# Will this change to a Trainium2 kernel pass its check?

The kernel runs 3 model parts in a row (unet, mamba780, pythia1b) on the 8 cores of one Trainium2 chip. It is written with Tile and Bass and kept as a source tree under src/, which a build step joins into one file. The check builds it, runs it in the instruction-level simulator with the race detector on, and compares the outputs with a reference. The source before the change passes.

## The change

~~~diff
--- a/src/mamba/ssd.py
+++ b/src/mamba/ssd.py
@@ -29,6 +29,17 @@
     g.tensor_tensor(heads(m["vdt"][:, b]), heads(m["vT"][:, b]), wide(m["dt"][:, b]), ALU.mult).then_inc(s.pool)
     proj.skip(kit, b, slice(0, 384), 0, 6)
     return n._replace(pool=n.pool + 2)
+def decays(kit, n, i):
+    s, b = kit.s, ORDER[i]
+    kit.nc.tensor.wait_ge(s.act, n.act)
+    kit.nc.tensor.wait_ge(s.dve, n.dve)
+    proj.decays(kit, DECAY[i], b)
+    kit.nc.scalar.wait_ge(s.dve, n.dve)
+    proj.fades(kit, n, b, (1, 2), DECAY[i])
+    return n._replace(pe=n.pe + 2, act=n.act + 6)
+def links(kit, n, i, act):
+    proj.links(kit, ORDER[i], i % 2, act - 6)
+    return n._replace(dve=n.dve + 6)
 def quadratic(kit, n, i, values_at, links_at):
     nc, m, s = kit.nc, kit.m, kit.s
     pe, b = nc.tensor, ORDER[i]
@@ -42,11 +53,12 @@
     mm.then_inc(s.pe)
     if b:
         pe.matmul(kit.ps[BEFORE[i]][:, 0:384], m["uS"][:, 4, 128 * b : 128 * b + 128], m["H"][:, b - 1], start=True, stop=True).then_inc(s.pe)
-def gated(kit, n, i, groups):
+    return n._replace(pe=n.pe + (2 if b else 1))
+def gated(kit, n, i, group):
     v, m, s = kit.nc.vector, kit.m, kit.s
     b = ORDER[i]
     inside = kit.ps[INSIDE[i]][:, 0:384]
-    v.wait_ge(s.pe, groups[-1])
+    v.wait_ge(s.pe, group)
     if b:
         v.tensor_tensor(heads(m["t1"]), heads(kit.ps[BEFORE[i]][:, 0:384]), wide(m["elr"][:, b]), ALU.mult).then_inc(s.dve)
         v.wait_ge(s.dve, n.dve + 1)
@@ -56,24 +68,13 @@
     else:
         v.tensor_tensor(m["yb"], inside, m["sz"][:, b], ALU.mult).then_inc(s.dve)
     return n._replace(dve=n.dve + (3 if b else 1))
-def chunk(kit, n, i, values_at):
+def turned(kit, n, i, gated_at):
     nc, m, s = kit.nc, kit.m, kit.s
     pe, v, g, b = nc.tensor, nc.vector, nc.gpsimd, ORDER[i]
-    if i:
-        pe.wait_ge(s.act, n.act)
-        pe.wait_ge(s.dve, n.dve)
-        proj.decays(kit, DECAY[i], b)
-        kit.nc.scalar.wait_ge(s.dve, n.dve)
-        proj.fades(kit, n, b, (1, 2), DECAY[i])
-        proj.links(kit, b, i % 2, n.act)
-        n = n._replace(pe=n.pe + 2, act=n.act + 6, dve=n.dve + 6)
-    quadratic(kit, n, i, values_at, n.dve)
-    groups = [n.pe + 1, n.pe + 2] if b else [n.pe + 1]
-    n = gated(kit, n, i, groups)._replace(pe=groups[-1])
     ys = m["ys"][:, i]
-    nc.scalar.wait_ge(s.dve, n.dve)
+    nc.scalar.wait_ge(s.dve, gated_at)
     nc.scalar.activation(m["t1"], m["yb"], ACT.Square, accum_out=ys[:, 384:386].bitcast(F32)).then_inc(s.act)
-    pe.wait_ge(s.dve, n.dve)
+    pe.wait_ge(s.dve, gated_at)
     ps = kit.psb(TURNED[i])
     for k in range(3):
         mm = pe.transpose(ps[:, 128 * k : 128 * k + 128], m["yb"][:, k::3], m["identb"])
@@ -87,4 +88,11 @@
     g.wait_ge(s.dve, n.dve + 3)
     exchange.send(kit, LANE[b], m[f"Y{b}"].bitcast(F32), ys[:, 0:386].bitcast(F32))
     return n._replace(pe=n.pe + 1, act=n.act + 1, dve=n.dve + 3, sent=n.sent + 16)
+def chunk(kit, n, i, values_at):
+    if i:
+        n = decays(kit, n, i)
+        n = links(kit, n, i, n.act)
+    n = quadratic(kit, n, i, values_at, n.dve)
+    n = gated(kit, n, i, n.pe)
+    return turned(kit, n, i, n.dve)
 
--- a/src/pythia/attn.py
+++ b/src/pythia/attn.py
@@ -58,10 +58,10 @@
         mm = pe.matmul(kit.ps[6][0:32, 256:257], m["prod"][:, e], m["onesf"][:, 0:1], start=e == 0, stop=e == 1)
     mm.then_inc(s.pe)
     return n._replace(pe=n.pe + 1)
-def turn(kit, n):
+def turn(kit, n, scored):
     nc, m, s = kit.nc, kit.m, kit.s
     v = nc.vector
-    v.wait_ge(s.pe, n.pe)
+    v.wait_ge(s.pe, scored)
     v.tensor_copy(m["s32"][:, FIRST:], kit.ps[5][:, FIRST:32]).then_inc(s.dve)
     nc.tensor.wait_ge(s.dve, n.dve + 1)
     nc.tensor.transpose(kit.ps[6][0:32, 0:128], m["s32"], m["identf"]).then_inc(s.pe)
@@ -72,7 +72,7 @@
 def softmax(kit, n):
     nc, m, s = kit.nc, kit.m, kit.s
     v, sx, p = nc.vector, m["sx"], m["pr"][:, 0:129]
-    v.wait_ge(s.dve, n.dve)
+    v.wait_ge(s.dve, n.dve - 1)
     v.tensor_reduce(sx[:, 0:1], m["sall"][:, 0:129], AX.X, ALU.max, negate=True).then_inc(s.dve)
     v.wait_ge(s.dve, n.dve + 1)
     v.tensor_scalar_mul(sx[:, 1:2], sx[:, 0:1], 0.0625).then_inc(s.dve)
--- a/src/pythia/block.py
+++ b/src/pythia/block.py
@@ -1,17 +1,26 @@
 from src.mamba import out, ssd
 from src.pythia import attn, ffn, final, norm
 def project(kit, n):
-    ready = n.dve + 24
-    n = norm.run(kit, n)
+    ready, decayed = n.dve + 24, []
+    def decays(kit, n):
+        decayed.append(ssd.decays(kit, n, 2))
+        return decayed[0]
+    n = norm.run(kit, n, decays)
+    n = ssd.links(kit, n, 2, decayed[0].act)
     n = attn.project(kit, n, ready)
     return ffn.up(kit, n, ready + 16), n
 def attend(kit, n, qkv, values):
     up = n
+    n = ssd.quadratic(kit, n, 2, values, qkv.dve)
+    inside = n.pe
     n = attn.combine(kit, n, qkv.act, qkv.dve)
     combined = n.dve
-    n = ssd.chunk(kit, n, 2, values)
+    n = ssd.gated(kit, n, 2, inside)
+    gated = n.dve
     n = attn.scores(kit, n, combined)
-    n = attn.turn(kit, n)
+    scored = n.pe
+    n = ssd.turned(kit, n, 2, gated)
+    n = attn.turn(kit, n, scored)
     n = ffn.hidden(kit, n, up.act, up.dve)
     hid = n.act - 1
     n = attn.softmax(kit, n)
@@ -19,8 +28,8 @@
     ffn.down(kit, hid)
     n = attn.weighted(kit, n)
     n = attn.values(kit, n, n.dve)
-    mixed = n.dve
+    n = ffn.attended(kit, n, n.dve)
+    n = final.send(kit, n)
     n = out.run(kit, n, 1, 0)
-    n = ffn.attended(kit, n, mixed)
-    return final.run(kit, n)
+    return final.finish(kit, n)
 
--- a/src/pythia/final.py
+++ b/src/pythia/final.py
@@ -1,12 +1,15 @@
 from src.common import exchange
 from src.common.kit import ALU
 from src.pythia.config import FIRST
-def run(kit, n):
-    nc, m, s = kit.nc, kit.m, kit.s
-    v, pe, g = nc.vector, nc.tensor, nc.gpsimd
+def send(kit, n):
+    g, m, s = kit.nc.gpsimd, kit.m, kit.s
     g.wait_ge(s.credit[0], 48)
     g.wait_ge(s.dve, n.dve)
     exchange.send(kit, 0, m["GP"], m["part"].rearrange("p c t -> p (c t)"))
+    return n._replace(sent=n.sent + 16)
+def finish(kit, n):
+    nc, m, s = kit.nc, kit.m, kit.s
+    v, pe = nc.vector, nc.tensor
     ps = kit.ps[5][:, 0:384].rearrange("p (c t) -> p c t", c=16)
     for lo, hi in ((0, 12), (12, 16)):
         pe.matmul(ps[:, lo:hi], m["identb"], m["xs"][:, lo % 12 : lo % 12 + hi - lo, FIRST:], start=lo == 0, stop=False)
@@ -25,5 +28,5 @@
     v.tensor_copy(m["orow"][:, 0:1024], kit.psb(6)[0:24]).then_inc(s.dve)
     nc.scalar.wait_ge(s.pe, n.pe + 3)
     nc.scalar.copy(m["orow"][:, 1024:2048], kit.psb(0)[0:24]).then_inc(s.act)
-    return n._replace(pe=n.pe + 3, act=n.act + 1, dve=n.dve + 2, sent=n.sent + 16)
+    return n._replace(pe=n.pe + 3, act=n.act + 1, dve=n.dve + 2)
 
--- a/src/pythia/norm.py
+++ b/src/pythia/norm.py
@@ -1,4 +1,5 @@
 from src.common import params
+from src.common import pe as pe_warm
 from src.common.kit import ALU
 from src.pythia.config import BA, BD, BM, BO, EPS, GA, GM
 from src.pythia.weights import PARAM_LOADS
@@ -14,7 +15,7 @@
     nc.vector.wait_ge(s.dve, n.dve + 1)
     nc.vector.tensor_tensor(m["bsum"], m["pp"][:, BO : BO + 16], m["pp"][:, BD : BD + 16], ALU.add).then_inc(s.dve)
     return n._replace(pe=n.pe + 1, dve=n.dve + 2)
-def run(kit, n):
+def run(kit, n, between):
     nc, m, s = kit.nc, kit.m, kit.s
     v, pe = nc.vector, nc.tensor
     x, st = m["Z2"].rearrange("p r c -> p (r c)")[R], m["lst"][R]
@@ -28,6 +29,7 @@
     mm.then_inc(s.pe)
     nc.scalar.wait_ge(s.pe, n.pe + 1)
     nc.scalar.copy(m["xs"], raw.rearrange("p (t k) -> p t k", k=32)).then_inc(s.act)
+    then = between(kit, n._replace(pe=n.pe + 1, act=n.act + 1))
     for i in range(3):
         v.bn_stats(st[:, 6 * i : 6 * i + 6], x[:, 512 * i : 512 * i + 512]).then_inc(s.dve)
     v.wait_ge(s.dve, n.dve + 1)
@@ -45,10 +47,11 @@
             pe.wait_ge(s.pool, n.pool + 1)
         else:
             pe.wait_ge(s.dve, n.dve + 5)
+        pe_warm.warm(kit, 5, 6)
         mm = pe.matmul(rows[:, i], st[:, col : col + 1].to_broadcast([32, 128]), m["identf"][R, R], start=True, stop=True)
     mm.then_inc(s.pe)
     v.wait_ge(s.act, n.act + 1)
-    v.wait_ge(s.pe, n.pe + 2)
+    v.wait_ge(s.pe, then.pe + 1)
     v.tensor_tensor(m["xh"], m["xs"], rows[:, 0:1].to_broadcast([128, 12, 32]), ALU.subtract).then_inc(s.dve)
     v.wait_ge(s.dve, n.dve + 7)
     v.tensor_tensor(m["xh"], m["xh"], rows[:, 1:2].to_broadcast([128, 12, 32]), ALU.mult).then_inc(s.dve)
@@ -57,5 +60,6 @@
         for t in range(16):
             g, b = (m["pp"][:, i + t : i + t + 1] for i in (gain, shift))
             v.tensor_scalar(m[name][:, t], m["xh"][:, t % 12], g, b, ALU.mult, ALU.add).then_inc(s.dve)
-    return n._replace(pe=n.pe + 2, act=n.act + 1, dve=n.dve + 40, pool=n.pool + 1)
+    pe_warm.warm(kit, 5, 8)
+    return then._replace(pe=then.pe + 1, dve=n.dve + 40, pool=n.pool + 1)
 
--- a/src/unet/weights.py
+++ b/src/unet/weights.py
@@ -1,16 +1,20 @@
 from concourse import bass
 from src.common import stream
 from src.unet.config import C1, C2, HEAD_PARAMS, PARAMS, ROWS, WK, WQ, WV, X
+def row(kit, name):
+    vec = kit.ins["unet_" + name]
+    return vec if len(vec.shape) == 2 else vec.unsqueeze(0)
 def begin(kit):
-    nc, m, ins, q = kit.nc, kit.m, kit.ins, kit.nc.scalar
-    stream.issue(kit, X, [(m["xo"], ins["unet_x"].rearrange("(b p) c -> p b c", p=128))])
-    row = lambda name: ins["unet_" + name] if len(ins["unet_" + name].shape) == 2 else ins["unet_" + name].unsqueeze(0)
+    m = kit.m
+    stream.issue(kit, X, [(m["xo"], kit.ins["unet_x"].rearrange("(b p) c -> p b c", p=128))])
     for i, name in enumerate(PARAMS):
-        q.dma_start(out=m["urow"][i : i + 1], in_=row(name)).then_inc(kit.s.par[0], 16)
+        kit.nc.scalar.dma_start(out=m["urow"][i : i + 1], in_=row(kit, name)).then_inc(kit.s.par[0], 16)
+def biases(kit):
+    q, m = kit.nc.sync, kit.m
     for name, dst, i in ROWS:
-        q.dma_start(out=m[dst][i : i + 1], in_=row(name)).then_inc(kit.s.par[1], 16)
+        q.dma_start(out=m[dst][i : i + 1], in_=row(kit, name)).then_inc(kit.s.par[1], 16)
     for i, name in enumerate(HEAD_PARAMS):
-        vec = ins["unet_" + name].rearrange("(t k) -> t k", k=128)
+        vec = kit.ins["unet_" + name].rearrange("(t k) -> t k", k=128)
         q.dma_start(out=m["hrow"][10 * i : 10 * i + 10], in_=vec).then_inc(kit.s.par[1], 16)
 def conv(kit, name, at):
     dst, loads = kit.m[name], []
@@ -22,6 +26,7 @@
 def convs(kit):
     begin(kit)
     conv(kit, "c1", C1)
+    biases(kit)
     for lane in range(3):
         stream.hold(kit, kit.s.recv[lane], 32)
     conv(kit, "c2", C2)
~~~

## Review

The diff moves Mamba chunk work into pythia norm and attention, splits final.run, and moves bias loads to the sync queue. Which files does src/ hold?

~~~text
$ wc -l src/*
    1 src/NAME
  206 src/build.py
   23 src/common/arena.py
   49 src/common/consts.py
   11 src/common/exchange.py
   36 src/common/groupnorm.py
   35 src/common/kit.py
    6 src/common/params.py
    4 src/common/pe.py
   13 src/common/stream.py
   10 src/main.py
   22 src/mamba/block.py
   14 src/mamba/config.py
   33 src/mamba/handover.py
   35 src/mamba/out.py
   62 src/mamba/plan.py
   67 src/mamba/prenorm.py
  209 src/mamba/proj.py
   89 src/mamba/ssd.py
   39 src/mamba/weights.py
  112 src/pythia/attn.py
   25 src/pythia/block.py
   21 src/pythia/cache.py
   20 src/pythia/config.py
   68 src/pythia/ffn.py
   28 src/pythia/final.py
   60 src/pythia/norm.py
   44 src/pythia/plan.py
   27 src/pythia/weights.py
   77 src/schedule.py
  170 src/unet/attn.py
   17 src/unet/config.py
  109 src/unet/conv.py
   75 src/unet/intake.py
   47 src/unet/output.py
   41 src/unet/plan.py
   43 src/unet/share.py
   43 src/unet/weights.py
 1991 total
~~~

The listing shows 38 files, with src/mamba/ssd.py at 89 lines and src/schedule.py at 77. What order of phases does src/schedule.py set, and which counts does it pass to the pythia block?

~~~text
$ cat -n src/schedule.py | sed -n '1,77p'
1	from src.common import consts, exchange, pe, stream
2	from src.common.kit import N
3	from src.mamba import block, handover, out, prenorm, proj
4	from src.mamba import plan as mamba_plan
5	from src.mamba import weights as mamba_weights
6	from src.pythia import block as pythia_block
7	from src.pythia import cache, norm
8	from src.pythia import plan as pythia_plan
9	from src.pythia import weights as pythia_weights
10	from src.pythia.config import END, OUT, V
11	from src.unet import attn, conv, intake, output, weights
12	from src.unet import plan as unet_plan
13	GRANTS = 8
14	ROWS = [*consts.ROWS, *unet_plan.ROWS, *mamba_plan.ROWS, *pythia_plan.ROWS]
15	def early_loads(kit):
16	    recv = kit.s.recv
17	    weights.convs(kit)
18	    stream.hold(kit, recv[2], 64)
19	    weights.projections(kit, "kq")
20	    stream.hold(kit, recv[2], 112)
21	    weights.projections(kit, "v")
22	    at = mamba_weights.run(kit)
23	    pythia_weights.cache(kit, "pK", at)
24	    stream.hold(kit, recv[5], 48)
25	    pythia_weights.cache(kit, "pV", V)
26	    pythia_weights.first(kit)
27	def unet(kit, n):
28	    n = consts.build(kit, n)
29	    early_loads(kit)
30	    n = intake.run(kit, n)
31	    n = conv.first(kit, n, mamba_weights.params)
32	    n = conv.second(kit, n, pythia_weights.parameters)
33	    n = attn.run(kit, n)
34	    n = cache.turn(kit, n, range(3), (2, 6))
35	    n = output.run(kit, n)
36	    return cache.turn(kit, n, range(3, 6), (2, 6))
37	def settle(kit, n):
38	    g, s = kit.nc.gpsimd, kit.s
39	    for lane, count in ((6, 64), (5, 64), (7, 16), (0, 128)):
40	        g.wait_ge(s.recv[lane], count)
41	    g.wait_ge(s.sent, n.sent)
42	    g.wait_ge(s.gone, 16 * GRANTS)
43	    for i in range(8):
44	        g.wait_ge(s.ring[i], 16 * ((END - 1 - i) // 8 + 1))
45	    g.sem_inc(s.settled, 1)
46	def run(kit):
47	    s, m, done = kit.s, kit.m, {}
48	    with kit.tc.tile_critical(name="all", done=done):
49	        n = unet(kit, N())
50	        turned = n.pe
51	        n = norm.setup(kit, n, 4)
52	        n = prenorm.setup(kit, n)
53	        pe.warm(kit, 1, 20)
54	        n = block.project(kit, n)
55	        stream.hold(kit, s.pe, turned)
56	        at = pythia_weights.rest(kit, "pwo", OUT)
57	        at = pythia_weights.rest(kit, "pdB", at)
58	        for name, group in (("pdA", 8), ("pdC", 17)):
59	            stream.hold(kit, s.pe, n.pe - proj.PE_END + group)
60	            at = pythia_weights.rest(kit, name, at)
61	        n = block.scan(kit, n)
62	        values = n.pool - 4
63	        rows = n
64	        n, qkv = pythia_block.project(kit, n)
65	        stream.hold(kit, s.pe, qkv.pe)
66	        pythia_weights.rest(kit, "pdD", at)
67	        n = pythia_block.attend(kit, n, qkv, values)
68	        settle(kit, n)
69	        done[s.act, rows.act] = [m["y0n"]]
70	        done[s.pool, rows.pool] = [m["y0n"]]
71	        done[s.act, n.act] = done[s.dve, n.dve] = [m["orow"]]
72	        done[s.pool, n.pool] = []
73	        done[s.settled, 1] = [ap for name, ap in m.items() if name not in ("y0n", "orow")] + kit.ps
74	    handover.store(kit)
75	    for b in range(3):
76	        out.store(kit, b)
77	    kit.nc.sync.dma_start(out=kit.outs[2], in_=m["orow"])
~~~

In the diff, src/mamba/ssd.py has decays, links and turned taken out of chunk; quadratic and gated were separate functions already. Which banks, tiles and waits does the file use before the change?

~~~text
$ cat -n src/mamba/ssd.py | sed -n '1,80p'
1	from src.common import exchange
2	from src.common.arena import F32
3	from src.common.kit import ACT, ALU
4	from src.mamba import proj
5	from src.mamba.config import ORDER
6	LANE = {2: 3, 0: 4, 1: 2}
7	INSIDE, BEFORE, DECAY, TURNED = (0, 5, 0), (3, None, 3), (None, (1, 2), (1, 2)), (4, 4, 7)
8	def wide(col):
9	    return col.unsqueeze(2).to_broadcast([128, 6, 64])
10	def heads(ap):
11	    return ap.rearrange("p (h e) -> p h e", h=6)
12	def states(kit, n):
13	    nc, m, s = kit.nc, kit.m, kit.s
14	    v = nc.vector
15	    nc.tensor.wait_ge(s.act, n.act)
16	    nc.tensor.wait_ge(s.dve, n.dve)
17	    for b in range(2):
18	        mm = nc.tensor.matmul(kit.ps[6 + b][:, 0:384], m["pn"][:, b], m["vde"][:, b], start=True, stop=True)
19	    mm.then_inc(s.pe)
20	    v.wait_ge(s.pe, n.pe + 1)
21	    v.tensor_tensor(heads(m["t1"]), heads(kit.ps[6][:, 0:384]), wide(m["ec"][:, 1]), ALU.mult).then_inc(s.dve)
22	    v.wait_ge(s.dve, n.dve + 1)
23	    v.tensor_tensor(m["H"][:, 1], m["t1"], kit.ps[7][:, 0:384], ALU.add).then_inc(s.dve)
24	    nc.scalar.wait_ge(s.dve, n.dve + 1)
25	    nc.scalar.copy(m["H"][:, 0], kit.ps[6][:, 0:384]).then_inc(s.act)
26	    return n._replace(pe=n.pe + 1, act=n.act + 1, dve=n.dve + 2)
27	def values(kit, n, b):
28	    g, m, s = kit.nc.gpsimd, kit.m, kit.s
29	    g.tensor_tensor(heads(m["vdt"][:, b]), heads(m["vT"][:, b]), wide(m["dt"][:, b]), ALU.mult).then_inc(s.pool)
30	    proj.skip(kit, b, slice(0, 384), 0, 6)
31	    return n._replace(pool=n.pool + 2)
32	def quadratic(kit, n, i, values_at, links_at):
33	    nc, m, s = kit.nc, kit.m, kit.s
34	    pe, b = nc.tensor, ORDER[i]
35	    inside = kit.ps[INSIDE[i]][:, 0:384]
36	    pe.wait_ge(s.pool, values_at)
37	    pe.wait_ge(s.dve, links_at)
38	    pe.matmul(inside, m["identb"], m["vs"][:, b], start=True, stop=False)
39	    for h in range(6):
40	        part = slice(64 * h, 64 * h + 64)
41	        mm = pe.matmul(inside[:, part], m["lk"][:, i % 2, h], m["vdt"][:, b, part], start=False, stop=h == 5)
42	    mm.then_inc(s.pe)
43	    if b:
44	        pe.matmul(kit.ps[BEFORE[i]][:, 0:384], m["uS"][:, 4, 128 * b : 128 * b + 128], m["H"][:, b - 1], start=True, stop=True).then_inc(s.pe)
45	def gated(kit, n, i, groups):
46	    v, m, s = kit.nc.vector, kit.m, kit.s
47	    b = ORDER[i]
48	    inside = kit.ps[INSIDE[i]][:, 0:384]
49	    v.wait_ge(s.pe, groups[-1])
50	    if b:
51	        v.tensor_tensor(heads(m["t1"]), heads(kit.ps[BEFORE[i]][:, 0:384]), wide(m["elr"][:, b]), ALU.mult).then_inc(s.dve)
52	        v.wait_ge(s.dve, n.dve + 1)
53	        v.tensor_tensor(m["t1"], m["t1"], inside, ALU.add).then_inc(s.dve)
54	        v.wait_ge(s.dve, n.dve + 2)
55	        v.tensor_tensor(m["yb"], m["t1"], m["sz"][:, b], ALU.mult).then_inc(s.dve)
56	    else:
57	        v.tensor_tensor(m["yb"], inside, m["sz"][:, b], ALU.mult).then_inc(s.dve)
58	    return n._replace(dve=n.dve + (3 if b else 1))
59	def chunk(kit, n, i, values_at):
60	    nc, m, s = kit.nc, kit.m, kit.s
61	    pe, v, g, b = nc.tensor, nc.vector, nc.gpsimd, ORDER[i]
62	    if i:
63	        pe.wait_ge(s.act, n.act)
64	        pe.wait_ge(s.dve, n.dve)
65	        proj.decays(kit, DECAY[i], b)
66	        kit.nc.scalar.wait_ge(s.dve, n.dve)
67	        proj.fades(kit, n, b, (1, 2), DECAY[i])
68	        proj.links(kit, b, i % 2, n.act)
69	        n = n._replace(pe=n.pe + 2, act=n.act + 6, dve=n.dve + 6)
70	    quadratic(kit, n, i, values_at, n.dve)
71	    groups = [n.pe + 1, n.pe + 2] if b else [n.pe + 1]
72	    n = gated(kit, n, i, groups)._replace(pe=groups[-1])
73	    ys = m["ys"][:, i]
74	    nc.scalar.wait_ge(s.dve, n.dve)
75	    nc.scalar.activation(m["t1"], m["yb"], ACT.Square, accum_out=ys[:, 384:386].bitcast(F32)).then_inc(s.act)
76	    pe.wait_ge(s.dve, n.dve)
77	    ps = kit.psb(TURNED[i])
78	    for k in range(3):
79	        mm = pe.transpose(ps[:, 128 * k : 128 * k + 128], m["yb"][:, k::3], m["identb"])
80	    mm.then_inc(s.pe)
~~~

src/schedule.py line 64 calls pythia_block.project with n after block.scan, and line 65 holds a stream on s.pe at qkv.pe; ssd.py line 7 names the PSUM banks of chunk 2. What do the pythia block's project and attend order before the change?

~~~text
$ cat -n src/pythia/block.py | sed -n '1,25p'
1	from src.mamba import out, ssd
2	from src.pythia import attn, ffn, final, norm
3	def project(kit, n):
4	    ready = n.dve + 24
5	    n = norm.run(kit, n)
6	    n = attn.project(kit, n, ready)
7	    return ffn.up(kit, n, ready + 16), n
8	def attend(kit, n, qkv, values):
9	    up = n
10	    n = attn.combine(kit, n, qkv.act, qkv.dve)
11	    combined = n.dve
12	    n = ssd.chunk(kit, n, 2, values)
13	    n = attn.scores(kit, n, combined)
14	    n = attn.turn(kit, n)
15	    n = ffn.hidden(kit, n, up.act, up.dve)
16	    hid = n.act - 1
17	    n = attn.softmax(kit, n)
18	    n = out.run(kit, n, 0, 0)
19	    ffn.down(kit, hid)
20	    n = attn.weighted(kit, n)
21	    n = attn.values(kit, n, n.dve)
22	    mixed = n.dve
23	    n = out.run(kit, n, 1, 0)
24	    n = ffn.attended(kit, n, mixed)
25	    return final.run(kit, n)
~~~

pythia/block.py showed norm.run, attn.project and ffn.up in project, and combine, chunk 2, scores, turn in attend. The decays inserted into norm.run come from ssd.decays, which calls proj.decays and proj.fades. Which PSUM banks, tiles and increments do proj.fades and proj.links touch?

~~~text
$ cat -n src/mamba/proj.py | sed -n '110,189p'
110	    silu_gate(1)
111	    dve(5)
112	    a.activation(m["dl"], m["dx"], ACT.Abs).then_inc(s.act)
113	    a.wait_ge(s.act, n.act + 7)
114	    a.activation(m["dl"], m["dl"], ACT.Exp, scale=-1.0).then_inc(s.act)
115	    a.wait_ge(s.act, n.act + 8)
116	    a.activation(m["dl"], m["dl"], ACT.Ln, bias=1.0).then_inc(s.act)
117	    pe(10)
118	    a.copy(m["gT"].rearrange("p b t -> p (b t)"), kit.ps[7][:, 0:384]).then_inc(s.act)
119	    pe(11)
120	    a.copy(m["pn"].rearrange("p b c -> p (b c)"), kit.psb(5)[:, 0:256]).then_inc(s.act)
121	    flat = lambda name: m[name].rearrange("p b h -> p (b h)")
122	    dve(15)
123	    a.activation(flat("ec"), kit.ps[6][:, 32:50], ACT.Exp).then_inc(s.act)
124	    a.activation(flat("elr"), flat("lr"), ACT.Exp).then_inc(s.act)
125	    a.activation(flat("dte"), flat("dte"), ACT.Exp).then_inc(s.act)
126	    fades(kit, n, 2, (15, 16), (3, 4))
127	    silu_conv(14, 2, 0)
128	    silu_conv(18, 1, 1)
129	    by_position(19, 2, 0)
130	    silu_conv(20, 5, 2)
131	    by_position(21, 1, 1)
132	    by_position(22, 5, 2)
133	def fades(kit, n, b, groups, banks):
134	    a, m, s = kit.nc.scalar, kit.m, kit.s
135	    for i in range(2):
136	        a.wait_ge(s.pe, n.pe + groups[i])
137	        for h in range(3):
138	            bias = m["nlr"][:, b, 3 * i + h : 3 * i + h + 1]
139	            a.activation(m["fd"][:, 3 * i + h], kit.ps[banks[i]][:, 128 * h : 128 * h + 128], ACT.Exp, bias=bias).then_inc(s.act)
140	def links(kit, b, slot, act):
141	    v, m, s = kit.nc.vector, kit.m, kit.s
142	    for h in range(6):
143	        v.wait_ge(s.act, act + 1 + h)
144	        v.tensor_tensor(m["lk"][:, slot, h], m["fd"][:, h], m["gT"][:, b], ALU.mult).then_inc(s.dve)
145	def run_dve(kit, n):
146	    nc, m, s = kit.nc, kit.m, kit.s
147	    v = nc.vector
148	    pe, act = (lambda k: v.wait_ge(s.pe, n.pe + k)), (lambda k: v.wait_ge(s.act, n.act + k))
149	    def scaled(group, bank, k):
150	        pe(group)
151	        v.tensor_tensor(m["up"][:, k, 3:387], kit.ps[bank][:, 0:384], m["rbc"], ALU.mult).then_inc(s.dve)
152	    def step(b):
153	        pe(Z_PE[b])
154	        v.scalar_tensor_tensor(m["dx"][:, b], kit.ps[Z_BANK[b]][:, 384:390], m["rst"][:, b : b + 1], m["dtb"], ALU.mult, ALU.add).then_inc(s.dve)
155	    def factors(k, bank, group):
156	        pe(group)
157	        for b, dst, f in ((0, m["vde"][:, 0], "dte"), (1, m["vde"][:, 1], "dte"), (2, m["vdt"][:, 2], "dt")):
158	            out = dst[:, 128 * k : 128 * k + 128].rearrange("p (h e) -> p h e", h=2)
159	            val = kit.psb(bank)[:, 128 * b : 128 * b + 128].rearrange("p (h e) -> p h e", h=2)
160	            v.tensor_tensor(out, val, m[f][:, b, 2 * k : 2 * k + 2].unsqueeze(2).to_broadcast([128, 2, 64]), ALU.mult).then_inc(s.dve)
161	    act(1)
162	    scaled(1, 0, 3)
163	    step(2)
164	    scaled(3, 1, 4)
165	    step(0)
166	    step(1)
167	    act(9)
168	    v.scalar_tensor_tensor(m["dt"], m["dx"], 0.0, m["dl"], ALU.max, ALU.add).then_inc(s.dve)
169	    v.wait_ge(s.dve, n.dve + 6)
170	    v.tensor_tensor(m["dA"], m["dt"], m["aneg"].unsqueeze(1).to_broadcast([128, 3, 6]), ALU.mult).then_inc(s.dve)
171	    scaled(9, 0, 0)
172	    flat = lambda name: m[name].rearrange("p b h -> p (b h)")
173	    v.wait_ge(s.dve, n.dve + 7)
174	    v.tensor_copy(m["dAb"][:, 0], flat("dA")).then_inc(s.dve)
175	    v.wait_ge(s.dve, n.dve + 9)
176	    v.tensor_tensor(flat("dx"), flat("dA"), m["dAb"][:, 0], ALU.subtract).then_inc(s.dve)
177	    v.wait_ge(s.dve, n.dve + 10)
178	    v.tensor_copy(m["dAb"][:, 1], flat("dx")).then_inc(s.dve)
179	    scaled(12, 1, 1)
180	    pe(13)
181	    v.tensor_copy(flat("lr"), kit.ps[6][:, 0:18]).then_inc(s.dve)
182	    v.tensor_scalar_mul(flat("nlr"), kit.ps[6][:, 0:18], -1.0).then_inc(s.dve)
183	    v.wait_ge(s.dve, n.dve + 13)
184	    v.tensor_tensor(flat("dte"), kit.ps[6][:, 32:50], flat("lr"), ALU.subtract).then_inc(s.dve)
185	    act(14)
186	    v.tensor_tensor(m["dte"], m["dte"], m["dt"], ALU.mult).then_inc(s.dve)
187	    links(kit, 2, 0, n.act + 14)
188	    scaled(17, 0, 2)
189	    v.wait_ge(s.dve, n.dve + 16)
~~~

The change also moves attention waits (turn on scored, softmax on one DVE count less). Which banks, tiles and counts do the attention functions in src/pythia/attn.py use?

~~~text
$ cat -n src/pythia/attn.py | sed -n '1,78p'
1	from src.common.kit import ACT, ALU, AX
2	from src.pythia.config import FIRST, QKV, V
3	from src.pythia.weights import PARAM_LOADS
4	def project(kit, n, ready):
5	    nc, m, s = kit.nc, kit.m, kit.s
6	    v, pe = nc.vector, nc.tensor
7	    halves = ((kit.ps[5], 0, 512), (kit.ps[6][:, 0:256], 512, 768))
8	    for load in range(QKV, QKV + 3):
9	        pe.wait_ge(s.ring[load % 8], 16 * (load // 8 + 1))
10	    pe.wait_ge(s.par[4], 16 * PARAM_LOADS)
11	    for t in range(16):
12	        pe.wait_ge(s.dve, ready - 15 + t)
13	        g = slice(32 * (t % 4), 32 * (t % 4) + 32)
14	        for ps, a, b in halves:
15	            pe.matmul(ps[g], m["hA"][:, t], m["pqkv"][:, t, a:b], start=t < 4, stop=t >= 12 and t % 4 != 0)
16	    for ps, a, b in halves:
17	        mm = pe.matmul(ps[0:32], m["ones"][0:1, 0:32], m["brow"][:, a:b], start=False, stop=True)
18	    mm.then_inc(s.pe)
19	    qk = kit.ps[5].rearrange("p (i e) -> p i e", i=2)
20	    lo, hi = qk[:, :, 0:32], qk[:, :, 32:64]
21	    cos, sin = (m["cs"][:, i : i + 1].to_broadcast([128, 2, 32]) for i in range(2))
22	    v.wait_ge(s.pe, n.pe + 1)
23	    for i, (a, b) in enumerate(((lo, cos), (hi, sin), (hi, cos), (lo, sin))):
24	        v.tensor_tensor(m["rt"][:, i], a, b, ALU.mult).then_inc(s.dve)
25	    v.tensor_copy(m["qkvp"][:, 0:2, 64:256], qk[:, :, 64:256]).then_inc(s.dve)
26	    v.wait_ge(s.dve, n.dve + 4)
27	    v.tensor_tensor(m["qkvp"][:, 0:2, 0:32], m["rt"][:, 0], m["rt"][:, 1], ALU.subtract).then_inc(s.dve)
28	    v.tensor_tensor(m["qkvp"][:, 0:2, 32:64], m["rt"][:, 2], m["rt"][:, 3], ALU.add).then_inc(s.dve)
29	    nc.scalar.wait_ge(s.pe, n.pe + 1)
30	    nc.scalar.copy(m["qkvp"][:, 2], kit.ps[6][:, 0:256]).then_inc(s.act)
31	    return n._replace(pe=n.pe + 1, act=n.act + 1, dve=n.dve + 7)
32	def combine(kit, n, act, dve):
33	    nc, m, s = kit.nc, kit.m, kit.s
34	    v = nc.vector
35	    flat, ps = m["qkvp"].rearrange("p k e -> p (k e)"), kit.ps[4][:, 0:192]
36	    nc.tensor.wait_ge(s.act, act)
37	    nc.tensor.wait_ge(s.dve, dve)
38	    for i in range(6):
39	        mm = nc.tensor.matmul(ps[:, 32 * i : 32 * i + 32], flat[:, 128 * i : 128 * i + 128], m["sel4b"], start=True, stop=True)
40	    mm.then_inc(s.pe)
41	    v.wait_ge(s.pe, n.pe + 1)
42	    v.tensor_copy(m["qT"], ps[:, 0:64].rearrange("p (e t) -> p e t", e=2)).then_inc(s.dve)
43	    v.tensor_copy(m["qkvT"].rearrange("p k t -> p (k t)"), ps).then_inc(s.dve)
44	    v.memset(m["s32"], 0.0).then_inc(s.dve)
45	    v.wait_ge(s.dve, n.dve + 2)
46	    v.tensor_tensor(m["prod"], m["qkvT"][:, 0:2], m["qkvT"][:, 2:4], ALU.mult).then_inc(s.dve)
47	    return n._replace(pe=n.pe + 1, dve=n.dve + 4)
48	def scores(kit, n, dve):
49	    nc, m, s = kit.nc, kit.m, kit.s
50	    pe, out = nc.tensor, kit.ps[5][:, 0:32]
51	    pe.wait_ge(s.dve, dve - 3)
52	    for b in range(24):
53	        t = FIRST + b
54	        for e in range(2):
55	            pe.matmul(out[:, t : t + 1], m["KT"][:, b, e], m["qT"][:, e, t : t + 1], start=e == 0, stop=e == 1)
56	    pe.wait_ge(s.dve, dve)
57	    for e in range(2):
58	        mm = pe.matmul(kit.ps[6][0:32, 256:257], m["prod"][:, e], m["onesf"][:, 0:1], start=e == 0, stop=e == 1)
59	    mm.then_inc(s.pe)
60	    return n._replace(pe=n.pe + 1)
61	def turn(kit, n):
62	    nc, m, s = kit.nc, kit.m, kit.s
63	    v = nc.vector
64	    v.wait_ge(s.pe, n.pe)
65	    v.tensor_copy(m["s32"][:, FIRST:], kit.ps[5][:, FIRST:32]).then_inc(s.dve)
66	    nc.tensor.wait_ge(s.dve, n.dve + 1)
67	    nc.tensor.transpose(kit.ps[6][0:32, 0:128], m["s32"], m["identf"]).then_inc(s.pe)
68	    v.wait_ge(s.pe, n.pe + 1)
69	    v.tensor_copy(m["sall"][:, 0:128], kit.ps[6][0:32, 0:128]).then_inc(s.dve)
70	    v.tensor_copy(m["sall"][:, 128:129], kit.ps[6][0:32, 256:257]).then_inc(s.dve)
71	    return n._replace(pe=n.pe + 1, dve=n.dve + 3)
72	def softmax(kit, n):
73	    nc, m, s = kit.nc, kit.m, kit.s
74	    v, sx, p = nc.vector, m["sx"], m["pr"][:, 0:129]
75	    v.wait_ge(s.dve, n.dve)
76	    v.tensor_reduce(sx[:, 0:1], m["sall"][:, 0:129], AX.X, ALU.max, negate=True).then_inc(s.dve)
77	    v.wait_ge(s.dve, n.dve + 1)
78	    v.tensor_scalar_mul(sx[:, 1:2], sx[:, 0:1], 0.0625).then_inc(s.dve)
~~~

In proj.fades, proj.links and attn.py up to line 78, counts on ACT and DVE can be followed. Which banks, waits and DVE increments do ffn.up, hidden, down and attended contain, so that softmax's lowered count can be judged?

~~~text
$ cat -n src/pythia/ffn.py | sed -n '1,68p'
1	from src.common.kit import ACT, ALU
2	from src.pythia.config import BU, DOWN, FIRST, OUT, UP
3	BANKS = (1, 2, 3, 7)
4	def up(kit, n, ready):
5	    nc, m, s = kit.nc, kit.m, kit.s
6	    pe = nc.tensor
7	    for load in range(UP, UP + 4):
8	        pe.wait_ge(s.ring[load % 8], 16 * (load // 8 + 1))
9	    for t in range(16):
10	        pe.wait_ge(s.dve, ready - 15 + t)
11	        g = slice(32 * (t % 4), 32 * (t % 4) + 32)
12	        for i in range(2):
13	            mm = pe.matmul(kit.ps[(3, 7)[i]][g], m["hM"][:, t], m["pup"][:, t, 512 * i : 512 * i + 512], start=t < 4, stop=t >= 12)
14	    mm.then_inc(s.pe)
15	    nc.vector.wait_ge(s.pe, n.pe + 1)
16	    nc.vector.tensor_copy(m["upS"][:, 0:512], kit.ps[3]).then_inc(s.dve)
17	    nc.scalar.wait_ge(s.pe, n.pe + 1)
18	    nc.scalar.copy(m["upS"][:, 512:1024], kit.ps[7]).then_inc(s.act)
19	    return n._replace(pe=n.pe + 1, act=n.act + 1, dve=n.dve + 1)
20	def hidden(kit, n, act, dve):
21	    nc, m, s = kit.nc, kit.m, kit.s
22	    ps = kit.ps[1][:, 0:256]
23	    nc.tensor.wait_ge(s.act, act)
24	    nc.tensor.wait_ge(s.dve, dve)
25	    for k in range(8):
26	        mm = nc.tensor.matmul(ps[:, 32 * k : 32 * k + 32], m["upS"][:, 128 * k : 128 * k + 128], m["sel4b"], start=True, stop=True)
27	    mm.then_inc(s.pe)
28	    bias = m["pp"][:, BU : BU + 8].unsqueeze(2).to_broadcast([128, 8, 32])
29	    nc.vector.wait_ge(s.pe, n.pe + 1)
30	    nc.vector.tensor_tensor(m["pre"], ps.rearrange("p (k t) -> p k t", k=8), bias, ALU.add).then_inc(s.dve)
31	    nc.scalar.wait_ge(s.dve, n.dve + 1)
32	    nc.scalar.activation(m["hid"], m["pre"], ACT.Gelu_apprx_tanh).then_inc(s.act)
33	    nc.scalar.activation(m["sx"][:, 4:5], m["mhalf"][0:32], ACT.Exp).then_inc(s.act)
34	    return n._replace(pe=n.pe + 1, act=n.act + 2, dve=n.dve + 1)
35	def product(kit, i, lhs, rhs, last):
36	    g = slice(32 * (i % 4), 32 * (i % 4) + 32)
37	    for k, bank in enumerate(BANKS):
38	        mm = kit.nc.tensor.matmul(kit.ps[bank][g], lhs, rhs[:, 512 * k : 512 * k + 512], start=i < 4, stop=last)
39	    return mm
40	def down(kit, act):
41	    pe, m, s = kit.nc.tensor, kit.m, kit.s
42	    for load in range(DOWN, DOWN + 4):
43	        pe.wait_ge(s.ring[load % 8], 16 * (load // 8 + 1))
44	    pe.wait_ge(s.act, act)
45	    rows = [m[name][:, k] for name, count in (("pdA", 2), ("pdB", 1), ("pdC", 2), ("pdD", 3)) for k in range(count)]
46	    for k in range(8):
47	        product(kit, k, m["hid"][:, k], rows[k], k in (6, 7))
48	def attended(kit, n, dve):
49	    nc, m, s = kit.nc, kit.m, kit.s
50	    pe = nc.tensor
51	    pe.wait_ge(s.ring[OUT % 8], 16 * (OUT // 8 + 1))
52	    pe.wait_ge(s.dve, dve)
53	    for e in range(2):
54	        mm = product(kit, 8 + e, m["mixT"][:, e], m["pwo"][:, e], True)
55	    mm.then_inc(s.pe)
56	    for k, bank in enumerate(BANKS):
57	        out = m["dsb"][:, 512 * k : 512 * k + 512]
58	        engine = (nc.vector, nc.scalar)[k % 2]
59	        engine.wait_ge(s.pe, n.pe + 1)
60	        (nc.scalar.copy(out, kit.ps[bank]).then_inc(s.act) if k % 2 else nc.vector.tensor_copy(out, kit.ps[bank]).then_inc(s.dve))
61	    for c in range(16):
62	        if c % 4 == 0:
63	            pe.wait_ge(*((s.act, n.act + c // 8 + 1) if c // 4 % 2 else (s.dve, n.dve + c // 8 + 1)))
64	        mm = pe.matmul(kit.ps[4][:, 32 * c : 32 * c + 32], m["dsb"][:, 128 * c : 128 * c + 128], m["sel4b"], start=True, stop=True)
65	    mm.then_inc(s.pe)
66	    nc.vector.wait_ge(s.pe, n.pe + 2)
67	    nc.vector.tensor_copy(m["part"], kit.ps[4].rearrange("p (c t) -> p c t", c=16)[:, :, FIRST:]).then_inc(s.dve)
68	    return n._replace(pe=n.pe + 2, act=n.act + 2, dve=n.dve + 3)
~~~

ffn.up lines 13 to 18 fill banks 3 and 7, read by DVE at qkv.dve+1 and ACT; in the changed quadratic PE waits on s.pool for values_at and on s.dve for qkv.dve, and in turned on s.dve for gated_at. Hazards: lost waits on banks 3 and 7, fd and lk memory shared earlier, lane 0 order. The bank question depends on the chunk order. Which block has index 2 in ORDER, and where are the names fd, lk, upS, hA, hM and urow, hrow placed in the plans?

~~~text
$ grep -rnE 'ORDER|"(fd|lk|xs|hA|hM|xh|rt|qkvp|urow|hrow|upS|GP|part|gT|nlr|dAb|pup|pqkv|prod|s32|sall|lst|Z2|pp|dsb|yb|t1)"[,:]' src
src/mamba/config.py:13:ORDER = (2, 0, 1)
src/mamba/plan.py:18:    ("t1", D + 33088, (128, 384), F32, M_SSD, P_AT),
src/mamba/plan.py:19:    ("yb", D + 34624, (128, 384), BF16, M_SSD, P_AT),
src/mamba/plan.py:38:    ("nlr", S + 864, (128, 3, 6), F32, M_PROJ, P_AT),
src/mamba/plan.py:42:    ("dAb", C, (128, 2, 18), BF16, M_PROJ, P_AT),
src/mamba/plan.py:47:    ("fd", S + 8224, (128, 6, 128), BF16, M_PROJ, P_AT),
src/mamba/plan.py:48:    ("lk", 47136, (128, 2, 6, 128), BF16, M_PROJ, P_AT),
src/mamba/plan.py:51:    ("gT", V + 2048, (128, 3, 128), BF16, M_SSD, P_AT),
src/mamba/plan.py:59:    ("Z2", 27648, (128, 8, 192), BF16, M_OUT, P_END),
src/mamba/ssd.py:5:from src.mamba.config import ORDER
src/mamba/ssd.py:34:    pe, b = nc.tensor, ORDER[i]
src/mamba/ssd.py:47:    b = ORDER[i]
src/mamba/ssd.py:61:    pe, v, g, b = nc.tensor, nc.vector, nc.gpsimd, ORDER[i]
src/pythia/norm.py:56:    for name, gain, shift in (("hA", GA, BA), ("hM", GM, BM)):
src/pythia/plan.py:7:    ("pqkv", 110720, (128, 16, 768), BF16, U_IN, P_QKV),
src/pythia/plan.py:8:    ("pup", 135296, (128, 16, 1024), BF16, U_IN, P_FF),
src/pythia/plan.py:18:    ("pp", C + 1920, (128, 112), F32, U_O, P_END),
src/pythia/plan.py:19:    ("xh", 3072, (128, 12, 32), F32, P_LN, P_LN),
src/pythia/plan.py:20:    ("xs", 192704, (128, 12, 32), BF16, P_LN, P_END),
src/pythia/plan.py:21:    ("hA", 68800, (128, 16, 32), BF16, P_LN, P_QKV),
src/pythia/plan.py:22:    ("hM", 69824, (128, 16, 32), BF16, P_LN, P_FF),
src/pythia/plan.py:23:    ("lst", 211968, (128, 32), F32, P_LN, P_LN),
src/pythia/plan.py:24:    ("qkvp", 199616, (128, 3, 256), BF16, P_QKV, P_QKV),
src/pythia/plan.py:25:    ("rt", 59392, (128, 4, 2, 32), F32, P_QKV, P_QKV),
src/pythia/plan.py:27:    ("s32", 4736, (128, 32), F32, P_QKV, P_AT),
src/pythia/plan.py:28:    ("prod", 4864, (128, 2, 32), F32, P_QKV, P_AT),
src/pythia/plan.py:33:    ("sall", 70848, (32, 132), F32, P_AT, P_AT),
src/pythia/plan.py:35:    ("upS", T, (128, 1024), BF16, P_QKV, P_FF),
src/pythia/plan.py:36:    ("dsb", T + 2048, (128, 2048), BF16, P_FF, P_FF),
src/pythia/plan.py:39:    ("part", 59392, (128, 16, 24), BF16, P_END, P_END),
src/pythia/plan.py:43:    ("GP", 33792, (128, 8, 384), BF16, P_LN, P_END),
src/unet/plan.py:21:    ("urow", E + 7008, (6, 160), BF16, U_IN, U_IN),
src/unet/plan.py:25:    ("hrow", E + 8288, (30, 128), BF16, U_IN, U_IN),
~~~

The counts that enter pythia project depend on block.scan. What runs between chunk 1 and the entry to norm.run?

~~~text
$ cat -n src/mamba/block.py | sed -n '1,22p'
1	from src.common import exchange
2	from src.mamba import handover, out, prenorm, proj, ssd
3	def project(kit, n):
4	    xg_at = n.dve + 2
5	    n = prenorm.run(kit, n)
6	    return proj.run(kit, n, xg_at)
7	def scan(kit, n):
8	    m, s, g = kit.m, kit.s, kit.nc.gpsimd
9	    n = ssd.states(kit, n)
10	    n = ssd.chunk(kit, n, 0, n.pool)
11	    n = ssd.values(kit, n, 0)
12	    first = n.pool
13	    n = handover.block(kit, n, 2, (1, 2))
14	    n = ssd.chunk(kit, n, 1, first)
15	    n = out.run(kit, n, 2, 7)
16	    n = ssd.values(kit, n, 1)
17	    for b in (0, 1, 3):
18	        n = handover.block(kit, n, b, (1, 2))
19	    g.wait_ge(s.act, n.act)
20	    exchange.grant(kit, 3, [m["Z0"], m["Z1"]])
21	    exchange.grant(kit, 0, [m["GP"]])
22	    return n
~~~

Whether the simulator reports an unordered pair in PSUM is open. Which lines in docs/ describe the race detector?

~~~text
$ grep -rnE 'race detect|data race|happens.before|races? (is|are)|unordered' docs
(library or docs, not printed)
~~~

The grep pointed to docs memories/02-psum.md lines 189 and 206. block.py lines 10 to 18 put chunks 0 and 1, out.run of block 2 and the handover on banks 1 and 2 ahead of norm. Which accesses to one bank does the page call a conflict?

~~~text
$ cat -n docs/trainium-docs/memories/02-psum.md | sed -n '183,212p'
(library or docs, not printed)
~~~

The handover blocks on banks 1 and 2 precede the decays that the change moves into norm.run. Which engine reads those banks, and do the returned counts cover it?

~~~text
$ cat -n src/mamba/handover.py | sed -n '1,33p'
1	from concourse import bass
2	from src.mamba.config import COLS
3	def block(kit, n, b, banks):
4	    nc, m, s = kit.nc, kit.m, kit.s
5	    a, g = nc.scalar, nc.gpsimd
6	    y = m["y0n"][:, b, 0:1280].rearrange("p (r x) -> p r x", x=160)
7	    nc.tensor.wait_ge(s.act, n.act)
8	    nc.tensor.wait_ge(s.dve, n.dve)
9	    if b == 3:
10	        nc.tensor.wait_ge(s.recv[6], 48)
11	    for half in range(2):
12	        for k in range(5):
13	            out = kit.psb(banks[half])[:, 128 * k : 128 * k + 128]
14	            mm = nc.tensor.transpose(out, m["G0"][:, 5 * half + k, 128 * b : 128 * b + 128], m["identb"])
15	        mm.then_inc(s.pe)
16	    first, second = (kit.psb(i)[:, 0:640].rearrange("p (t k) -> p t k", k=128) for i in banks)
17	    a.wait_ge(s.pe, n.pe + 1)
18	    a.copy(y[:, 0:5, 0:128], first).then_inc(s.act)
19	    a.wait_ge(s.pe, n.pe + 2)
20	    a.copy(y[:, 5:8, 0:128], second[:, 0:3]).then_inc(s.act)
21	    for i in range(2):
22	        a.copy(y[:, :, 128 + 16 * i : 144 + 16 * i], second[:, 3 + i].rearrange("p (r k) -> p r k", r=8)).then_inc(s.act)
23	    n = n._replace(pe=n.pe + 2, act=n.act + 4)
24	    if b == 3:
25	        return n
26	    g.wait_ge(s.act, n.act)
27	    g.tensor_copy(m["y0n"][:, b, 1280:1536], m["y0n"][:, b, 0:256]).then_inc(s.pool)
28	    g.wait_ge(s.pool, n.pool + 1)
29	    g.tensor_copy(m["xres"][:, b], m["y0n"][:, b, bass.ds(kit.core["gpsimd"] * COLS, COLS)]).then_inc(s.pool)
30	    return n._replace(pool=n.pool + 2)
31	def store(kit):
32	    out = kit.outs[0].rearrange("(b p) c -> p b c", p=128)
33	    kit.nc.sync.dma_start(out=out, in_=kit.m["y0n"][:, :, 0:1280])
~~~

02-psum.md says unordered accesses by two engines to one bank and quadrant are reported. Does the check report a conflict on bank 3 or 7?

## Verdict

1. The change puts ssd.quadratic before attn.combine with links_at = qkv.dve, and in ssd.turned PE waits on gated_at alone before its transposes.
2. ffn.up fills banks 3 and 7 (ffn.py 13). DVE copies bank 3 at qkv.dve+1 (16), ACT copies bank 7 at qkv.act+1 (18); block.py 7 returns qkv before these increments.
3. Before, chunk made PE wait for n.act and n.dve, taken after ffn.up (ssd.py 63-64), so both copies had ended.
4. Now quadratic writes bank 3 (BEFORE[2], ORDER[2] = 1) after waits on values_at and qkv.dve; the copy is one DVE count later. Nothing orders them. This weighs most and likely fires first.
5. Bank 7 (TURNED[2]) is open likewise: combine waits qkv.act, one short; gated waits on PE and DVE, not ACT.
6. Banks 1 and 2: handover reads them with ACT, and decays wait n.act. The ACT count matches: decays add 6. fd and lk keep their lifetimes (src/mamba/plan.py 47-48).
7. softmax: hidden adds one DVE count, so n.dve-1 still covers sall.
8. The lane 0 grant precedes norm (src/mamba/block.py 21), and part is copied before its send; no blocking seen.
9. The detector reports accesses by two engines to the same bank and quadrant that nothing orders: data race.

Forecast: data race.

## The check

~~~text
tile_stack_unet_mamba780_pythia1b.py: 36 modules, 1851 lines
E   concourse.bass_interp.WorkerRaceCondition: Worker process crashed during simulation: 1 (exit code 1), 2 (exit code 1), 3 (exit code 1), 4 (exit code 1), 5 (exit code 1), 6 (exit code 1), 7 (exit code 1), 8 (exit code 1)
E   Worker 1 raised bass_rust.PsumBankConflict: PSUM bank conflict (core 0): PE WRITE(bank3) and the earlier DVE READ(bank3) both use PSUM bank 3, partitions 0-31, and nothing orders them: the earlier instruction is DVE instruction #310 and engine PE is only synchronized with DVE instructions through #309. Two engines may not access one 2048-byte PSUM bank within the same 32-partition quadrant at the same time, reads included and whether or not their bytes overlap (here partitions 0-127 on DVE and 0-127 on PE): the bank is one single-ported RAM per partition and the hardware does not arbitrate. On trn2 the NEFF runs to completion and NRT reports TRAINIUM_NC_ERROR_TYPE_PSUM_COLLISION (NRT_EXEC_COMPLETED_WITH_ERR, code 1004), a colliding read can return corrupted data and a colliding Activation or DVE write is mostly dropped; measured for every pairing of a PE write, an Activation read or write and a DVE read or write in one block, clean across quadrants and across banks. Order the two with a semaphore wait, or put them on different banks. (neuron-cc's scheduler fences such pairs, in a
E   Prior Instruction I-2485 : DVE TensorCopy wait:S[pe_at]>=106 out=[dt.bfloat16@timed_kernel/upS_227_set:[[1024, 128], [1, 512]]] in=[dt.float32@bank3_set:[[512, 128], [1, 512]]]  update:S[dve_at]++1 layer=timed_kernel
E   Current Instruction I-2500 :  PE Matmult out=[dt.float32@bank3_set:[[512, 128], [1, 384]]] in=[dt.bfloat16@timed_kernel/H_187_set:[[768, 128], [1, 384]], dt.bfloat16@timed_kernel/uS_150_set+1664:[[1920, 128], [1, 128]]] start_tensor_calc=True stop_tensor_calc=True tile_size=(128, 128) tile_position=(0, 0)  update:S[pe_at]++1 layer=timed_kernel
E   Prior READ AP: PhysicalAccessPattern(ap=[[512, 128], [1, 512]], offset=0, dtype=dt.float32, dynamic_ap_info=None, memref='bank3', memsetref='bank3_set', shape_register=None, bass_ap=None)
E   Current WRITE AP: PhysicalAccessPattern(ap=[[512, 128], [1, 384]], offset=0, dtype=dt.float32, dynamic_ap_info=None, memref='bank3', memsetref='bank3_set', shape_register=None, bass_ap=None)
E   Prior Instruction Traceback:
E     File "test_sim_stack_unet_mamba780_pythia1b.py", line 1161, in test_tile_stack_unet_mamba780_pythia1b
E       _rtest()
E     File "test_sim_stack_unet_mamba780_pythia1b.py", line 867, in test_tile_stack_unet_mamba780_pythia1b
E       _ret = tile_stack_unet_mamba780_pythia1b_kernel(tc, ins, outs)
E     File "src/main.py:10, in tile_stack_unet_mamba780_pythia1b_kernel
E       schedule__run(kit)
E     File "src/schedule.py:64, in schedule__run
E       n, qkv = pythia_block__project(kit, n)
E     File "src/pythia/block.py:11, in pythia_block__project
E       return pythia_ffn__up(kit, n, ready + 16), n
E     File "src/pythia/ffn.py:16, in pythia_ffn__up
E       nc.vector.tensor_copy(m["upS"][:, 0:512], kit.ps[3]).then_inc(s.dve)
E   Current Instruction Traceback:
E     File "test_sim_stack_unet_mamba780_pythia1b.py", line 1161, in test_tile_stack_unet_mamba780_pythia1b
E       _rtest()
E     File "test_sim_stack_unet_mamba780_pythia1b.py", line 867, in test_tile_stack_unet_mamba780_pythia1b
E       _ret = tile_stack_unet_mamba780_pythia1b_kernel(tc, ins, outs)
E     File "src/main.py:10, in tile_stack_unet_mamba780_pythia1b_kernel
E       schedule__run(kit)
E     File "src/schedule.py:67, in schedule__run
E       n = pythia_block__attend(kit, n, qkv, values)
E     File "src/pythia/block.py:14, in pythia_block__attend
E       n = mamba_ssd__quadratic(kit, n, 2, values, qkv.dve)
E     File "src/mamba/ssd.py:55, in mamba_ssd__quadratic
E       pe.matmul(kit.ps[mamba_ssd__BEFORE[i]][:, 0:384], m["uS"][:, 4, 128 * b : 128 * b + 128], m["H"][:, b - 1], start=True, stop=True).then_inc(s.pe)
E   (The other workers' errors are in this exception's `raised`, and on stderr.)
1 failed
~~~

## Finding the cause

The check reported PsumBankConflict on bank 3 between I-2485 of ffn.py line 16 and I-2500 of ssd.py line 55, with PE synchronized through DVE #309 and the copy being #310. This run is to show whether waits on both copies out of ffn.up's banks cure the conflict, and whether any other pair is reported.

The message names the PE write of bank 3 at ssd.py line 55 and the earlier DVE read of bank 3 at ffn.py line 16. ffn.up fills banks 3 and 7; DVE then copies bank 3 as count qkv.dve+1, and ACT copies bank 7 as count qkv.act+1. The change calls quadratic with qkv.dve, a count taken before ffn.up, so PE is synchronized through DVE #309 and may overwrite the bank while #310 reads it. The old chunk waited for n.act and n.dve after ffn.up. Bank 7 has the same gap: turned makes PE wait for gated_at on DVE alone, and in combine the PE wait on s.act is for qkv.act, one short of the ACT copy. The change moved chunk's PE waits on s.act and s.dve, with decays, ahead of ffn.up.

~~~diff
--- a/src/mamba/ssd.py
+++ b/src/mamba/ssd.py
@@ -74,6 +74,7 @@
     ys = m["ys"][:, i]
     nc.scalar.wait_ge(s.dve, gated_at)
     nc.scalar.activation(m["t1"], m["yb"], ACT.Square, accum_out=ys[:, 384:386].bitcast(F32)).then_inc(s.act)
+    pe.wait_ge(s.act, n.act)
     pe.wait_ge(s.dve, gated_at)
     ps = kit.psb(TURNED[i])
     for k in range(3):
--- a/src/pythia/block.py
+++ b/src/pythia/block.py
@@ -11,7 +11,7 @@
     return ffn.up(kit, n, ready + 16), n
 def attend(kit, n, qkv, values):
     up = n
-    n = ssd.quadratic(kit, n, 2, values, qkv.dve)
+    n = ssd.quadratic(kit, n, 2, values, up.dve)
     inside = n.pe
     n = attn.combine(kit, n, qkv.act, qkv.dve)
     combined = n.dve
~~~

The kernel likely passes: quadratic starts after the DVE copy of bank 3, turned starts after the ACT copy of bank 7, and the added ACT count is reached before the Square activation, so it likely causes no deadlock in the other chunks.

~~~text
tile_stack_unet_mamba780_pythia1b.py: 36 modules, 1852 lines
Relative error of output 0 in the simulator: 3.719e-03
Relative error of output 1 in the simulator: 5.310e-03
Relative error of output 2 in the simulator: 6.141e-03
1 passed
~~~

The fix was run again with one part left out at a time (lines of the changed kernel):
- src/mamba/ssd.py:77: needed; without it: E   concourse.bass_interp.WorkerRaceCondition: Worker process crashed during simulation: 1 (exit code 1), 2 (exit code 1), 3 (exit code 1), 4 (exit code 1), 5 (exit code 1), 6 (exit code 1), 7 (exit c
- src/pythia/block.py:14: needed; without it: E   concourse.bass_interp.WorkerRaceCondition: Worker process crashed during simulation: 1 (exit code 1), 2 (exit code 1), 3 (exit code 1), 4 (exit code 1), 5 (exit code 1), 6 (exit code 1), 7 (exit c

## Why

The change calls ssd.quadratic in src/pythia/block.py with qkv.dve, a count of s.dve taken before ffn.up. The DVE copy of bank 3 (src/pythia/ffn.py line 16) is one count later, so nothing ordered quadratic's PE write after that read; the first run reported PsumBankConflict, with PE synchronized through DVE #309 and the copy being #310. For bank 7, PE in turned waited on s.dve alone, and in combine on s.act for qkv.act, one short of the ACT copy. The version with up.dve and the wait on n.act passed; leaving out either gave a WorkerRaceCondition whose cut-off text names no bank.

In the source before the change and in the version that passed, chunk 2's PE writes to banks 3 and 7 followed waits covering ffn.up's copies; in each failing run at least one such wait was missing or too low.

Read before the verdict: src/schedule.py:1-77, src/mamba/ssd.py:1-80, src/pythia/block.py:1-25, src/mamba/proj.py:110-189, src/pythia/attn.py:1-78, src/pythia/ffn.py:1-68, src/mamba/block.py:1-22, docs/trainium-docs/memories/02-psum.md:183-212, src/mamba/handover.py:1-33.
